# Will this change to a Trainium2 kernel pass its check?

The kernel runs 3 model parts in a row (whispe, codegen350, persimmon) on the 8 cores of one Trainium2 chip. It is written with Tile and Bass and kept as a source tree under src/, which a build step joins into one file. The check builds it, runs it in the instruction-level simulator with the race detector on, and compares the outputs with a reference. The source before the change passes.

## The change

~~~diff
--- a/src/persimmon/config.py
+++ b/src/persimmon/config.py
@@ -3,8 +3,8 @@
 _DOWN = tuple((f"wd3{n}", slice(None), "persimmon_w_down", "(p f) n -> p f n", dict(p=128), (slice(None), slice(2 * n, 2 * n + 2)), (128, 2, 2048)) for n in range(4))
 LOADS = (
     (_UP[0:1], "start", "mlp3"),
-    (_UP[1:2], "start", "mlp3", (("mg", 8),)),
-    (_UP[2:3], "attn1", "mlp3", (("q1_wf", 8), ("q1_fb", 3))),
+    (_UP[1:2], "start", "mlp3"),
+    (_UP[2:3], "attn1", "mlp3", (("q1_wf", 8), ("q1_fb", 3), ("q2_mm", 3))),
     (_UP[3:4], "mlp1", "mlp3", (("ln_x", 4), ("q2_mm", 3))),
     (_DOWN[0:1], "mlp1", "mlp3", (("ln_x", 4), ("q2_mm", 3))),
     (_DOWN[1:2], "qkv2", "mlp3", (("up", 8),)),
--- a/src/schedule/second.py
+++ b/src/schedule/second.py
@@ -15,10 +15,9 @@
     f1.pool_collect(k, 1)
     for j in (1, 0):
         f2.pool_collect(k, j)
-    for q in (10, 11, 12):
+    for q in (10, 11, 12, 13):
         d3.pool(k, q)
     f3.pool_gather(k, 0)
-    d3.pool(k, 13)
 def dve(k):
     own.dve_stats(k, f2.HAND3)
     own.dve_moments(k, f2.HAND3)
@@ -46,10 +45,9 @@
         u3.act_relu(k, tile)
         if tile == 1:
             f2.act_rows(k)
-    for q in (10, 11, 12):
+    for q in (10, 11, 12, 13):
         d3.act(k, q)
     f3.act_rows(k, 0)
-    d3.act(k, 13)
 def pe(k):
     f2.pe_residual(k, 1)
     warm.pe(k, 6, 4)
@@ -70,11 +68,10 @@
         if tile == 1:
             f2.pe_residual(k, 0)
             f2.pe_sum(k, 0)
-    for q in (10, 11, 12):
+    for q in (10, 11, 12, 13):
         d3.pe(k, q)
     f3.pe_residual(k)
     f3.pe_sum(k, 0)
-    d3.pe(k, 13)
 def emit(k, loads):
     stream.issue(k, loads, 15)
     pool(k)
~~~

## Review

The diff moves d3.pool, d3.act and d3.pe of q 13 ahead of the f3 gather, rows and residual in src/schedule/second.py, drops the wait of one weight load and adds a wait to another. What order do the engines follow in that file, and which modules do d3, f2 and f3 name?

~~~text
$ cat -n src/schedule/second.py | sed -n '1,80p'
1	from src.codegen350 import finish as f2
2	from src.codegen350 import mlp as m2
3	from src.common import mlp, stream, warm
4	from src.common import ownnorm as own
5	from src.persimmon import down as d3
6	from src.persimmon import finish as f3
7	from src.persimmon import up as u3
8	from src.schedule.common import end
9	from src.whispe import finish as f1
10	def pool(k):
11	    own.pool_rstd(k, f2.HAND3)
12	    own.pool_gather_halves(k, f2.HAND3, "e6", "nall3")
13	    mlp.pool_part(k, 9, "e51", "land21")
14	    k.pool.wait_ge(k.s["r_e6b"], 16)
15	    f1.pool_collect(k, 1)
16	    for j in (1, 0):
17	        f2.pool_collect(k, j)
18	    for q in (10, 11, 12):
19	        d3.pool(k, q)
20	    f3.pool_gather(k, 0)
21	    d3.pool(k, 13)
22	def dve(k):
23	    own.dve_stats(k, f2.HAND3)
24	    own.dve_moments(k, f2.HAND3)
25	    own.dve_scale(k, f2.HAND3)
26	    own.dve_lift(k, f2.HAND3)
27	    mlp.dve_part(k, 9, m2.PIECES[9][1][1])
28	    f1.dve_rows(k)
29	    for c in range(8):
30	        u3.gain(k, c)
31	    for tile in range(8):
32	        u3.dve_square(k, tile)
33	        if tile == 1:
34	            f2.dve_rows(k)
35	    for q in (10, 11, 12, 13):
36	        d3.dve(k, q)
37	def act(k):
38	    own.act_keep(k, f2.HAND3)
39	    own.act_scale(k, f2.HAND3)
40	    own.act_lift(k, f2.HAND3)
41	    mlp.act_part(k, 9, m2.PIECES[9][1][0])
42	    f1.act_rows(k)
43	    for c in u3.ON_ACT:
44	        u3.act_gain(k, c)
45	    for tile in range(8):
46	        u3.act_relu(k, tile)
47	        if tile == 1:
48	            f2.act_rows(k)
49	    for q in (10, 11, 12):
50	        d3.act(k, q)
51	    f3.act_rows(k, 0)
52	    d3.act(k, 13)
53	def pe(k):
54	    f2.pe_residual(k, 1)
55	    warm.pe(k, 6, 4)
56	    f2.pe_sum(k, 1)
57	    m2.pe_down(k, 9)
58	    k.pe.wait_ge(k.s["da"], 9)
59	    k.pe.wait_ge(k.s["db"], 9)
60	    own.pe_turn(k, f2.HAND3)
61	    k.pe.wait_ge(k.s["da"], 10)
62	    k.pe.wait_ge(k.s["db"], 10)
63	    f1.pe_residual(k, 1)
64	    f1.pe_sum(k, 1)
65	    k.pe.wait_ge(k.s["ln_ea"], 4)
66	    k.pe.wait_ge(k.s["ln_eb"], 4)
67	    warm.pe(k, 7, 1)
68	    for tile in range(8):
69	        u3.pe(k, tile)
70	        if tile == 1:
71	            f2.pe_residual(k, 0)
72	            f2.pe_sum(k, 0)
73	    for q in (10, 11, 12):
74	        d3.pe(k, q)
75	    f3.pe_residual(k)
76	    f3.pe_sum(k, 0)
77	    d3.pe(k, 13)
78	def emit(k, loads):
79	    stream.issue(k, loads, 15)
80	    pool(k)
~~~

Lines 10-80 gave the order on pool, dve, act and pe: dve keeps q 10 to 13 last and has no f3 call there; d3 is src/persimmon/down.py, f3 is src/persimmon/finish.py. From the import on line 5: which waits, increments and tiles do d3.pool, d3.act, d3.pe and d3.dve use for q 13?

~~~text
$ cat -n src/persimmon/down.py | sed -n '1,60p'
1	from src.common import mlp
2	from src.persimmon.config import HIDDEN
3	REMOTE = tuple(f"r_e7{x}" for x in range(4))
4	PIECES = {10: (0, 0, (0, 1)), 11: (1, 0, (2, 3)), 12: (0, 1, (0, 1)), 13: (1, 1, (2, 3))}
5	def pe(k, q):
6	    m, block, banks = PIECES[q]
7	    if q == 10:
8	        k.pe.wait_ge(k.s["y1_a"], 1)
9	        k.pe.wait_ge(k.s["y1_b"], 1)
10	    if q >= 12:
11	        k.pe.wait_ge(k.s["da"], q - 1)
12	        k.pe.wait_ge(k.s["db"], q - 1)
13	    for half in (0, 1):
14	        at = 1024 * block + 512 * half
15	        for f in range(HIDDEN):
16	            if q == 10 and half == 0:
17	                k.pe.wait_ge(k.s["u3_sq"], f + 1)
18	            if q == 10 and half == 0 and f == 6:
19	                k.pe.wait_ge(k.s["w5"], 16)
20	            mm = k.pe.matmul(k.bank[banks[half]][:], k.t["hid3"][:, f, m], k.t[f"wd3{f // 2}"][:, f % 2, at:at + 512], start=f == 0, stop=f == 7)
21	        mm.then_inc(k.s["dn"], 1)
22	def act(k, q):
23	    mlp.act_part(k, q, PIECES[q][2][0])
24	def dve(k, q):
25	    mlp.dve_part(k, q, PIECES[q][2][1])
26	def pool(k, q):
27	    mlp.pool_part(k, q, f"e7{q - 10}", f"land3{q - 10}")
~~~

src/persimmon/down.py showed q 13 writes banks 2 and 3 after da and db reach 12 and increments dn at each half; act, dve and pool call mlp.act_part, dve_part and pool_part of src/common/mlp.py. What do those parts wait for, and which send buffers do they reuse?

~~~text
$ cat -n src/common/mlp.py | sed -n '1,75p'
1	from typing import NamedTuple
2	from src.common.exchange import deal_rows
3	from src.common.types import ACT, ALU
4	AGAIN = {4: 16, 5: 16, 6: 16, 7: 16, 8: 32, 13: 16}
5	SEMS = ("mg", "up", "ge", "dn", "da", "db")
6	class Ffn(NamedTuple):
7	    u: int
8	    tokens: int
9	    hall: str
10	    arrival: tuple
11	    gain: int
12	    bias: int
13	    wu: str
14	    b_up: int
15	    ubanks: tuple
16	    hid: str
17	    wd: str
18	def dve_gain(k, f):
19	    hall, vf = k.t[f.hall], k.t["vf"]
20	    k.dve.wait_ge(k.s["c_vec"], 3)
21	    for c in range(8):
22	        if c % 4 == 0:
23	            k.dve.wait_ge(k.s["r_" + f.arrival[c // 4]], 16)
24	        part = hall[:, :, c, :]
25	        g, b = vf[:, f.gain + c:f.gain + c + 1], vf[:, f.bias + c:f.bias + c + 1]
26	        k.dve.tensor_scalar(part, part, g, b, ALU.mult, ALU.add).then_inc(k.s["mg"], 1)
27	def pe_up(k, f, tile, chunks=range(8)):
28	    bank, col = f.ubanks[tile]
29	    out = k.bank[bank][:, col:col + 8 * f.tokens].rearrange("p (r t) -> p r t", r=8)
30	    for c in chunks:
31	        if tile == 0:
32	            k.pe.wait_ge(k.s["mg"], 8 * f.u + c + 1)
33	        mm = k.pe.matmul(out, k.t[f.wu][:, c, tile::4], k.t[f.hall][:, :, c, :], start=c == 0, stop=c == 7)
34	    if chunks[-1] == 7:
35	        mm.then_inc(k.s["up"], 1)
36	def act_gelu(k, f, tile):
37	    bank, col = f.ubanks[tile]
38	    k.act.wait_ge(k.s["c_vec"], 3)
39	    last = max(i for i in range(4) if f.ubanks[i][0] == bank)
40	    k.act.wait_ge(k.s["up"], 4 * f.u + last + 1)
41	    n = f.tokens // 16
42	    src = k.bank[bank][:, col:col + 8 * f.tokens].rearrange("p (r m i) -> p r m i", r=8, m=n)
43	    dst = k.t[f.hid][:, tile].rearrange("p m (r i) -> p r m i", r=8)
44	    k.act.activation(dst, src, ACT.Gelu_apprx_tanh, bias=k.t["vf"][:, f.b_up + tile:f.b_up + tile + 1]).then_inc(k.s["ge"], 1)
45	def pe_down(k, f, m, banks, extra=None, first=False, halves=(0, 1)):
46	    hid, wd = k.t[f.hid], k.t[f.wd]
47	    for half in halves:
48	        cols, out = slice(512 * half, 512 * half + 512), k.bank[banks[half]][:]
49	        for i in range(4):
50	            if first and half == 0:
51	                k.pe.wait_ge(k.s["ge"], 4 * f.u + i + 1)
52	            mm = k.pe.matmul(out, hid[:, i, m], wd[:, i, cols], start=i == 0, stop=i == 3 and extra is None)
53	        if extra is not None:
54	            mm = k.pe.matmul(out, extra[0], extra[1][:, cols], start=False, stop=True)
55	        mm.then_inc(k.s["dn"], 1)
56	def act_part(k, q, bank):
57	    k.act.wait_ge(k.s["dn"], 2 * q + 1)
58	    if q in AGAIN:
59	        k.act.wait_ge(k.s[f"p{q % 4}"], AGAIN[q])
60	    k.act.copy(k.t[f"part{q % 4}"][:, 0:512], k.bank[bank][:]).then_inc(k.s["da"], 1)
61	def dve_part(k, q, bank):
62	    k.dve.wait_ge(k.s["dn"], 2 * q + 2)
63	    if q in AGAIN:
64	        k.dve.wait_ge(k.s[f"p{q % 4}"], AGAIN[q])
65	    k.dve.tensor_copy(k.t[f"part{q % 4}"][:, 512:1024], k.bank[bank][:]).then_inc(k.s["db"], 1)
66	def pool_part(k, q, name, land):
67	    k.pool.wait_ge(k.s["da"], q + 1)
68	    k.pool.wait_ge(k.s["db"], q + 1)
69	    deal_rows(k, name, k.t[land][:], k.t[f"part{q % 4}"][:], f"p{q % 4}")
~~~

Line 6 of src/schedule/second.py names src/persimmon/finish.py as f3. Which banks, semaphores and tiles do f3.pe_residual, pe_sum, act_rows and pool_gather use, and could they meet banks 2 and 3 or the counts of q 13?

~~~text
$ cat -n src/persimmon/finish.py | sed -n '1,70p'
1	from src.common.exchange import gather
2	SEMS = ("y2_x", "y2_a")
3	REMOTE = ("r_y20", "r_y21")
4	BANK = 4
5	def pe_residual(k):
6	    for n in range(4):
7	        out, cols, half = k.bank[BANK][32 * n:32 * n + 32, :], slice(512 * n, 512 * n + 512), n % 2
8	        k.pe.matmul(out, k.t["ones"][0:1, 0:32], k.t["bd3"][:, cols], start=True, stop=False)
9	        k.pe.matmul(out, k.t["ident"][0:32, 0:32], k.t["y11"][:, 512 * half:512 * half + 512], start=False, stop=False)
10	def pe_sum(k, block):
11	    for m in (0, 1):
12	        x = 2 * block + m
13	        k.pe.wait_ge(k.s[f"r_e7{x}"], 16)
14	        for half in (0, 1):
15	            n = 2 * block + half
16	            sel = k.t["sel"][:, 80 - 16 * m:112 - 16 * m]
17	            mm = k.pe.matmul(k.bank[BANK][32 * n:32 * n + 32, :], sel, k.t[f"land3{x}"][:, 512 * half:512 * half + 512], start=False, stop=m == 1)
18	    mm.then_inc(k.s["y2_x"], 1)
19	def act_rows(k, block):
20	    r = slice(64 * block, 64 * block + 64)
21	    k.act.wait_ge(k.s["y2_x"], block + 1)
22	    k.act.copy(k.t[f"y2{block}"][:], k.bank[BANK][r, :]).then_inc(k.s["y2_a"], 1)
23	def pool_gather(k, block):
24	    k.pool.wait_ge(k.s["y2_a"], block + 1)
25	    gather(k, f"y2{block}", k.t[f"got2{block}"][:], k.t[f"y2{block}"][:])
26	def store(k, n):
27	    out = k.outs[2].rearrange("(c i) (n d) -> n i c d", c=8, n=4)
28	    queue = k.act if n == 3 else k.sp
29	    queue.dma_start(out[n], k.t[f"got2{n // 2}"][32 * (n % 2):32 * (n % 2) + 32])
~~~

src/common/mlp.py lines 4 and 56-69 showed q 13 waits for dn at 27 and 28 and p1 at 16; src/persimmon/finish.py showed bank 4, and block 0 waiting for r_e70 and r_e71. The diff's other file drops the mg wait of the second up load and adds a q2_mm wait to the third. Which tiles and waits does src/persimmon/config.py list?

~~~text
$ cat -n src/persimmon/config.py | sed -n '1,60p'
1	T, OWN, HIDDEN = 256, 32, 8
2	_UP = tuple((f"wu3{n}", slice(None), "persimmon_w_up", "(s p k) n -> s p k n", dict(s=2, p=128), (n // 2, slice(None), slice(4 * (n % 2), 4 * (n % 2) + 4)), (128, 4, 1024)) for n in range(4))
3	_DOWN = tuple((f"wd3{n}", slice(None), "persimmon_w_down", "(p f) n -> p f n", dict(p=128), (slice(None), slice(2 * n, 2 * n + 2)), (128, 2, 2048)) for n in range(4))
4	LOADS = (
5	    (_UP[0:1], "start", "mlp3"),
6	    (_UP[1:2], "start", "mlp3", (("mg", 8),)),
7	    (_UP[2:3], "attn1", "mlp3", (("q1_wf", 8), ("q1_fb", 3))),
8	    (_UP[3:4], "mlp1", "mlp3", (("ln_x", 4), ("q2_mm", 3))),
9	    (_DOWN[0:1], "mlp1", "mlp3", (("ln_x", 4), ("q2_mm", 3))),
10	    (_DOWN[1:2], "qkv2", "mlp3", (("up", 8),)),
11	    (_DOWN[2:3], "qkv2", "mlp3", (("dn", 12),)),
12	    (_DOWN[3:4], "hand3", "mlp3", (("dn", 20), ("u3_gb", 1))),
13	)
~~~

Line 4 of src/common/mlp.py shows q 13 waits for p1 at 16 while q 9 is absent from AGAIN. The diff also drops the mg wait on a load. Where are start, attn1 and mlp3, the p counters and the wu3 tiles handled in src?

~~~text
$ grep -rnE 'wu3|mlp3|"attn1"|"start"|"p[0-3]"|f"p\{|sem_clear|\.clear\(|"q2_mm"|"q1_fb"|"q1_wf"|def (issue|gather|deal_rows)' src
src/common/arena.py:5:STAGES = ("start", "norm1", "qkv1", "attn1", "out1", "mlp1", "hand2", "qkv2", "attn2", "mlp2", "hand3", "mlp3", "end")
src/common/arena.py:10:    first: str = "start"
src/common/stream.py:19:def issue(k, loads, n):
src/common/mlp.py:59:        k.act.wait_ge(k.s[f"p{q % 4}"], AGAIN[q])
src/common/mlp.py:64:        k.dve.wait_ge(k.s[f"p{q % 4}"], AGAIN[q])
src/common/mlp.py:69:    deal_rows(k, name, k.t[land][:], k.t[f"part{q % 4}"][:], f"p{q % 4}")
src/common/plan.py:16:    "vrow0": Place(B + 19 * KB, (1, 18 * 128), BF, "start", "norm1"),
src/common/exchange.py:4:def gather(k, name, dst, src, local="sent"):
src/common/exchange.py:8:def deal_rows(k, name, dst, src, local):
src/common/sems.py:2:PARTS = tuple(f"p{i}" for i in range(4))
src/whispe/config.py:10:    (_QKV, "start", "qkv1"),
src/whispe/config.py:11:    (_WO[:1], "start", "out1"),
src/whispe/config.py:12:    (_WO[1:], "start", "out1"),
src/whispe/config.py:13:    ((("wu1", _ALL, "whispe_w_up", "(p k) n -> p k n", dict(p=128), (), (128, 8, 512)),), "start", "hand2"),
src/whispe/config.py:14:    ((("wd1", _ALL, "whispe_w_down", "(p f) n -> p f n", dict(p=128), (), (128, 4, 1024)),), "start", "hand2"),
src/whispe/plan.py:5:    {f"x{m}": Place(_a + 2 * KB * m, (128, 1024), BF, "start", "norm1") for m in range(6)}
src/whispe/plan.py:6:    | {f"n{m}": Place(_a + 12 * KB + 2 * KB * m, (128, 1024), BF, "start", "norm1") for m in range(3)}
src/whispe/plan.py:8:    | {f"{n}1{h}": Place(_a + 30 * KB + 1536 * i, (128, 768), BF, "start", "attn1")
src/whispe/plan.py:11:        "v1": Place(_a + 36 * KB, (128, 6, 2, 66), BF, "start", "attn1"),
src/whispe/plan.py:12:        "pT10": Place(_a + 38 * KB, (128, 2, 1536), BF, "attn1", "attn1"),
src/whispe/plan.py:13:        "pT11": Place(_a + 44 * KB, (128, 2, 1536), BF, "attn1", "attn1"),
src/whispe/plan.py:14:        "mix1": Place(_a + 50 * KB, (128, 2, 128), BF, "attn1", "attn1"),
src/whispe/plan.py:15:        "n1_st": Place(_a + 51 * KB, (128, 6, 12), F32, "start", "norm1"),
src/whispe/plan.py:16:        "n1_mv": Place(_a + 51 * KB + 288, (128, 6, 2), F32, "start", "norm1"),
src/whispe/plan.py:17:        "n1_ve": Place(_a + 51 * KB + 352, (128, 8), F32, "start", "norm1"),
src/whispe/plan.py:18:        "n1_rs": Place(_a + 51 * KB + 384, (128, 8), F32, "start", "norm1"),
src/whispe/plan.py:19:        "n1_nb": Place(_a + 51 * KB + 576, (128, 8), F32, "start", "norm1"),
src/whispe/plan.py:20:        "qb1": Place(_a + 51 * KB + 608, (128, 2), F32, "start", "qkv1"),
src/whispe/plan.py:21:        "vb1": Place(_a + 51 * KB + 640, (1, 128), BF, "start", "qkv1"),
src/whispe/plan.py:22:        "wf1": Place(_b + 13 * KB, (128, 3, 8, 128), BF, "start", "qkv1"),
src/whispe/plan.py:23:        "a1_mx": Place(_a + 51 * KB + 416, (128, 6, 2, 2), F32, "attn1", "attn1"),
src/whispe/plan.py:24:        "a1_nm": Place(_a + 51 * KB + 512, (128, 6, 2), BF, "attn1", "attn1"),
src/whispe/plan.py:25:        "a1_rc": Place(_a + 51 * KB + 544, (128, 6, 2), F32, "attn1", "attn1"),
src/whispe/plan.py:28:        "mixT10": Place(_b, (128, 8, 64), BF, "attn1", "out1"),
src/whispe/plan.py:29:        "mixT11": Place(_b + 1024, (128, 8, 32), BF, "attn1", "out1"),
src/whispe/plan.py:30:        "mixR10": Place(_b + 1536, (128, 8, 64), BF, "attn1", "out1"),
src/whispe/plan.py:31:        "mixR11": Place(_b + 2560, (128, 8, 32), BF, "attn1", "out1"),
src/whispe/plan.py:32:        "xo": Place(_b + 3 * KB, (96, 1024), BF, "start", "out1"),
src/whispe/fold.py:3:SEMS = ("q1_wf", "q1_fs", "q1_fb")
src/whispe/fold.py:9:        k.dve.tensor_scalar_mul(k.t["wf1"][:, :, c], k.t["wqkv1"][:, :, c], k.t["vf"][:, g + c:g + c + 1]).then_inc(k.s["q1_wf"], 1)
(81 lines in all)
~~~

src/persimmon/config.py lines 6-7 showed wu31 live from start behind mg 8, and wu32 live from attn1 behind q1_wf and q1_fb; the diff adds q2_mm there. The other listing was cut at 40 lines and did not show placements of wu3 tiles. Which lines place the weights, part, land3 and got2 tiles, and define the bases and the loads?

~~~text
$ grep -rnE 'LOADS|wu3|wd3|hall1|"?y2\{|"got2|got2\{|part\{|land3|"hid3|^ *_?[aAbB](, _?[a-zA-Z]+)* = |for _a|_a, _b|_dist|sem_(sub|set|dec|clear)|PARTS|s\[f?"p' src
src/main.py:28:    loads = tuple(stream.Load(*x) for x in c1.LOADS + c2.LOADS + c3.LOADS)
src/common/arena.py:31:    a, b = STAGES.index(first), STAGES.index(last)
src/common/mlp.py:59:        k.act.wait_ge(k.s[f"p{q % 4}"], AGAIN[q])
src/common/mlp.py:60:    k.act.copy(k.t[f"part{q % 4}"][:, 0:512], k.bank[bank][:]).then_inc(k.s["da"], 1)
src/common/mlp.py:64:        k.dve.wait_ge(k.s[f"p{q % 4}"], AGAIN[q])
src/common/mlp.py:65:    k.dve.tensor_copy(k.t[f"part{q % 4}"][:, 512:1024], k.bank[bank][:]).then_inc(k.s["db"], 1)
src/common/mlp.py:69:    deal_rows(k, name, k.t[land][:], k.t[f"part{q % 4}"][:], f"p{q % 4}")
src/common/plan.py:31:} | {f"part{i}": Place(RING + 2 * KB * i, (128, 1024), BF, "mlp1", "end") for i in range(4)}
src/common/sems.py:2:PARTS = tuple(f"p{i}" for i in range(4))
src/common/softmax.py:80:    b = n // 2
src/whispe/config.py:9:LOADS = (
src/whispe/mlp.py:6:    Ffn(0, 64, "hall10", ("e20a", "e20b"), *_VEC, ((0, 0), (1, 0), (2, 0), (3, 0)), "hid10", "wd1"),
src/whispe/mlp.py:7:    Ffn(1, 32, "hall11", ("e21", "e21"), *_VEC, ((2, 0), (2, 256), (3, 0), (3, 256)), "hid11", "wd1"),
src/whispe/plan.py:3:_a, _b = A, B
src/whispe/plan.py:38:        "hall10": Place(_b + 13 * KB, (128, 8, 8, 64), BF, "out1", "mlp1"),
src/whispe/plan.py:39:        "hall11": Place(_b + 21 * KB, (128, 8, 8, 32), BF, "out1", "hand2"),
src/whispe/fold.py:26:        b = COL["whispe_b_" + n]
src/persimmon/down.py:20:            mm = k.pe.matmul(k.bank[banks[half]][:], k.t["hid3"][:, f, m], k.t[f"wd3{f // 2}"][:, f % 2, at:at + 512], start=f == 0, stop=f == 7)
src/persimmon/down.py:27:    mlp.pool_part(k, q, f"e7{q - 10}", f"land3{q - 10}")
src/persimmon/config.py:2:_UP = tuple((f"wu3{n}", slice(None), "persimmon_w_up", "(s p k) n -> s p k n", dict(s=2, p=128), (n // 2, slice(None), slice(4 * (n % 2), 4 * (n % 2) + 4)), (128, 4, 1024)) for n in range(4))
src/persimmon/config.py:3:_DOWN = tuple((f"wd3{n}", slice(None), "persimmon_w_down", "(p f) n -> p f n", dict(p=128), (slice(None), slice(2 * n, 2 * n + 2)), (128, 2, 2048)) for n in range(4))
src/persimmon/config.py:4:LOADS = (
src/persimmon/plan.py:9:    "hid3": Place(B + 15 * KB, (128, 8, 2, 128), BF, "mlp3", "mlp3"),
src/persimmon/plan.py:12:    "got20": Place(B + 28 * KB, (64, 8, 512), BF, "mlp3", "end"),
src/persimmon/plan.py:13:    "got21": Place(A + KB, (64, 8, 512), BF, "hand3", "end"),
src/persimmon/plan.py:14:} | {f"land3{q}": Place(B + 19 * KB + 2 * KB * q, (128, 1024), BF, "mlp3", "mlp3") for q in range(4)}
src/persimmon/up.py:37:        mm = k.pe.matmul(out, k.t[f"wu3{n // 4}"][:, n % 4, tile::HIDDEN], k.t["hT3"][:, n], start=x == 0, stop=x == 15)
src/persimmon/up.py:40:    b = COL["persimmon_b_up"] + tile
src/persimmon/up.py:46:    b = COL["persimmon_b_up"] + tile
src/persimmon/up.py:48:    out = k.t["hid3"][:, tile].rearrange("p m t -> p (m t)")
src/persimmon/finish.py:17:            mm = k.pe.matmul(k.bank[BANK][32 * n:32 * n + 32, :], sel, k.t[f"land3{x}"][:, 512 * half:512 * half + 512], start=False, stop=m == 1)
src/persimmon/finish.py:22:    k.act.copy(k.t[f"y2{block}"][:], k.bank[BANK][r, :]).then_inc(k.s["y2_a"], 1)
src/persimmon/finish.py:25:    gather(k, f"y2{block}", k.t[f"got2{block}"][:], k.t[f"y2{block}"][:])
src/persimmon/finish.py:29:    queue.dma_start(out[n], k.t[f"got2{n // 2}"][32 * (n % 2):32 * (n % 2) + 32])
src/schedule/common.py:7:from src.common.sems import PARTS, RING
src/schedule/common.py:18:LOCAL = RING + PARTS + ("sent", "end1", "end2", "end3") + consts.SEMS + ownnorm.SEMS + mlp.SEMS
src/schedule/ends.py:2:SOONER = "wu30 wu31 wu32 wu33 wd30 wd31 wd32 hid2 mixT2 wd2 wo2"
src/schedule/ends.py:3:ABSENT = "land21 wd33 y10 y11 hT3"
src/schedule/ends.py:6:    "own3 nall3 hT3 lm_st lm_mv lm_ve lm_rs lm_nb lm_n wu30 wu31 wu32 wu33 rl0 rl1 wd30 wd31 wd32 hid3 land30 land31 land32 land33 bd3"
src/schedule/ends.py:8:THIRD = "land32 land33 sel y21 got21"
(53 lines in all)
~~~

The listing showed land3 tiles at B+19 KB plus 2 KB per q, got20 at B+28 KB, part tiles on RING, and name lists with wu31, land32, land33, y21 and got21 in src/schedule/ends.py; it showed no address for wu3 or wd3. What do those lists in ends.py make an engine wait for after d3 and f3?

~~~text
$ cat -n src/schedule/ends.py | sed -n '1,70p'
1	from src.common import arena
2	SOONER = "wu30 wu31 wu32 wu33 wd30 wd31 wd32 hid2 mixT2 wd2 wo2"
3	ABSENT = "land21 wd33 y10 y11 hT3"
4	SECOND = (
5	    "hid2 wd2 wo2 mixT2 land20 land21 land22 land23 sel ones ident bd2 y0 y10 y11 half vf x1h x1l land14 land15 bd1 "
6	    "own3 nall3 hT3 lm_st lm_mv lm_ve lm_rs lm_nb lm_n wu30 wu31 wu32 wu33 rl0 rl1 wd30 wd31 wd32 hid3 land30 land31 land32 land33 bd3"
7	)
8	THIRD = "land32 land33 sel y21 got21"
9	def _tensors(k, names):
10	    return [k.t[n][:] for n in names]
11	def _banks(k, *banks):
12	    return [k.bank[i][:] for i in banks]
13	def _parts(k, values):
14	    return {(k.s[f"p{i}"], v): _tensors(k, [f"part{i}"]) for i, v in values.items()}
15	def first(k, places):
16	    s, skip = k.s, SOONER.split() + ABSENT.split()
17	    names = [n for n in arena.used(places, "start", "mlp2") if n not in skip]
18	    done = {(s["end1"], 4): _tensors(k, names) + _banks(k, 0, 1)}
19	    for slot, value, name in ((8, 16, "wu30"), (9, 16, "wu31"), (0, 64, "wu32"), (1, 32, "wu33"), (2, 32, "wd30"), (3, 32, "wd31"),
20	                              (4, 32, "wd32"), (5, 64, "wo2"), (7, 16, "wd2")):
21	        done[s[f"w{slot}"], value] = _tensors(k, [name])
22	    done |= {(s["ge"], 12): _tensors(k, ["hid2"]), (s["a2_lf"], 4): _tensors(k, ["mixT2"])}
23	    done |= _parts(k, {0: 48, 1: 32, 2: 32, 3: 32})
24	    done[s["p0"], 48] += _banks(k, 2, 3)
25	    done[s["p2"], 32] += _banks(k, 4, 5)
26	    done[s["p3"], 32] += _banks(k, 6, 7)
27	    done |= {(s["sent"], 16 * 9): _tensors(k, ["y0", "own2"]), (s["r_hello"], 16): _tensors(k, ["hello"])}
28	    done |= {(s["r_y00"], 16): [k.d["y00"][:, :]]}
29	    return done
30	def second(k):
31	    s = k.s
32	    done = {(s["end2"], 4): _tensors(k, SECOND.split()) + _banks(k, 0, 1, 2, 3, 5, 6, 7)}
33	    done |= {(s["w5"], 16): _tensors(k, ["wd33"]), (s["y2_a"], 1): _banks(k, 4)}
34	    done |= _parts(k, {0: 16, 1: 32, 2: 16, 3: 16})
35	    done |= {(s["sent"], 16 * 6): _tensors(k, ["y0", "y10", "y11", "y20"])}
36	    for name in ("y01", "y10", "y11"):
37	        done[s["r_" + name], 16] = [k.d[name][:, :]]
38	    done |= {(s["r_y20"], 16): _tensors(k, ["got20"])}
39	    return done
40	def third(k):
41	    s = k.s
42	    done = {(s["end3"], 3): _tensors(k, THIRD.split()) + _banks(k, 4)}
43	    done |= {(s["sent"], 16): _tensors(k, ["y21"]), (s["r_y21"], 16): _tensors(k, ["got21"])}
44	    return done
~~~

src/schedule/ends.py lines 19-35 showed wu31 on w9 at 16, wu32 on w0 at 64, and second() expecting p1 at 32, sent at 96 and y2_a at 1; line 38 gives r_y20. No engine order stands there. stream.issue was met at src/common/stream.py line 19: in which queue order are loads issued, and can the new q2_mm wait block one that q2_mm needs?

~~~text
$ cat -n src/common/stream.py | sed -n '1,60p'
1	from typing import NamedTuple
2	from src.common.arena import SLOT, SLOTS, WEIGHTS, Place
3	from src.common.types import BF
4	class Load(NamedTuple):
5	    parts: tuple
6	    first: str
7	    last: str
8	    credit: tuple = ()
9	def places(loads):
10	    out = {}
11	    for n, load in enumerate(loads):
12	        at = WEIGHTS + SLOT * (n % SLOTS)
13	        for name, *_, shape in load.parts:
14	            if name not in out:
15	                out[name] = Place(at, shape, BF, load.first, load.last)
16	                at += out[name].bytes
17	        assert at <= WEIGHTS + SLOT * (n % SLOTS + 1), n
18	    return out
19	def issue(k, loads, n):
20	    load = loads[n]
21	    for name, value in load.credit:
22	        k.sp.wait_ge(k.s[name], value)
23	    for name, to, source, pattern, sizes, cut, _ in load.parts:
24	        view = k.ins[source].rearrange(pattern, **sizes)
25	        k.sp.dma_start(k.t[name][to], view[cut]).then_inc(k.s[f"w{n % SLOTS}"], 16)
~~~

src/common/stream.py lines 12 and 19-25 showed fixed addresses by load number and waits on the sp queue; lines shown do not give the issue order. The old gather held q 13 behind r_e70 and r_e71, so a remote write to land33 at B+25 KB now goes sooner. Who else lies near B+25 KB, and who increments q2_mm?

~~~text
$ grep -rnE 'Place\(_?[bB]\b|q2_mm|^(A|B|KB|SLOT|SLOTS|WEIGHTS|RING)\b.* = |^_[a-z].* = ' src
src/common/arena.py:4:SLOT, SLOTS = 8 * KB, 10
src/common/plan.py:16:    "vrow0": Place(B + 19 * KB, (1, 18 * 128), BF, "start", "norm1"),
src/common/sems.py:1:RING = tuple(f"w{i}" for i in range(10))
src/common/types.py:6:KB = 1024
src/whispe/plan.py:3:_a, _b = A, B
src/whispe/plan.py:22:        "wf1": Place(_b + 13 * KB, (128, 3, 8, 128), BF, "start", "qkv1"),
src/whispe/plan.py:28:        "mixT10": Place(_b, (128, 8, 64), BF, "attn1", "out1"),
src/whispe/plan.py:29:        "mixT11": Place(_b + 1024, (128, 8, 32), BF, "attn1", "out1"),
src/whispe/plan.py:30:        "mixR10": Place(_b + 1536, (128, 8, 64), BF, "attn1", "out1"),
src/whispe/plan.py:31:        "mixR11": Place(_b + 2560, (128, 8, 32), BF, "attn1", "out1"),
src/whispe/plan.py:32:        "xo": Place(_b + 3 * KB, (96, 1024), BF, "start", "out1"),
src/whispe/plan.py:33:        "x1h": Place(_b + 5 * KB, (96, 1024), BF, "out1", "hand3"),
src/whispe/plan.py:34:        "x1l": Place(_b + 7 * KB, (96, 1024), BF, "out1", "hand3"),
src/whispe/plan.py:35:        "ln_n": Place(_b + 9 * KB, (96, 1024), BF, "out1", "hand2"),
src/whispe/plan.py:36:        "own10": Place(_b + 11 * KB, (128, 8, 64), BF, "out1", "mlp1"),
src/whispe/plan.py:37:        "own11": Place(_b + 12 * KB, (128, 8, 32), BF, "out1", "mlp1"),
src/whispe/plan.py:38:        "hall10": Place(_b + 13 * KB, (128, 8, 8, 64), BF, "out1", "mlp1"),
src/whispe/plan.py:39:        "hall11": Place(_b + 21 * KB, (128, 8, 8, 32), BF, "out1", "hand2"),
src/whispe/plan.py:40:        "hid10": Place(_b + 25 * KB, (128, 4, 4, 128), BF, "mlp1", "mlp1"),
src/whispe/plan.py:41:        "hid11": Place(_b + 29 * KB, (128, 4, 2, 128), BF, "mlp1", "hand2"),
src/whispe/plan.py:42:        "ln_st": Place(_b + 31 * KB, (96, 12), F32, "out1", "hand2"),
src/whispe/plan.py:43:        "ln_mv": Place(_b + 31 * KB + 64, (96, 2), F32, "out1", "hand2"),
src/whispe/plan.py:44:        "ln_ve": Place(_b + 31 * KB + 96, (96, 8), F32, "out1", "hand2"),
src/whispe/plan.py:45:        "ln_rs": Place(_b + 31 * KB + 128, (96, 8), F32, "out1", "hand2"),
src/whispe/plan.py:46:        "ln_nb": Place(_b + 31 * KB + 160, (96, 8), F32, "out1", "hand2"),
src/whispe/plan.py:48:    | {f"land1{q}": Place(_b + 32 * KB + 2 * KB * q, (128, 1024), BF, "mlp1", "hand2" if q < 4 else "hand3") for q in range(6)}
src/persimmon/config.py:8:    (_UP[3:4], "mlp1", "mlp3", (("ln_x", 4), ("q2_mm", 3))),
src/persimmon/config.py:9:    (_DOWN[0:1], "mlp1", "mlp3", (("ln_x", 4), ("q2_mm", 3))),
src/persimmon/plan.py:4:    "own3": Place(B, (128, 8, 32), BF, "hand3", "mlp3"),
src/persimmon/plan.py:5:    "nall3": Place(B + KB, (128, 8, 8, 32), BF, "hand3", "mlp3"),
src/persimmon/plan.py:7:    "rl0": Place(B + 13 * KB, (128, 256), F32, "mlp3", "mlp3"),
src/persimmon/plan.py:8:    "rl1": Place(B + 14 * KB, (128, 256), F32, "mlp3", "mlp3"),
src/persimmon/plan.py:9:    "hid3": Place(B + 15 * KB, (128, 8, 2, 128), BF, "mlp3", "mlp3"),
src/persimmon/plan.py:10:    "y20": Place(B + 27 * KB, (64, 512), BF, "mlp3", "end"),
src/persimmon/plan.py:11:    "y21": Place(B + 36 * KB, (64, 512), BF, "mlp3", "end"),
src/persimmon/plan.py:12:    "got20": Place(B + 28 * KB, (64, 8, 512), BF, "mlp3", "end"),
src/persimmon/plan.py:14:} | {f"land3{q}": Place(B + 19 * KB + 2 * KB * q, (128, 1024), BF, "mlp3", "mlp3") for q in range(4)}
src/codegen350/qkv.py:2:SEMS = ("q2_pad", "q2_mm", "q2_cs", "q2_rt", "q2_ea", "q2_ed", "q2_vt", "q2_vp", "q2_vv")
src/codegen350/qkv.py:18:            mm.then_inc(k.s["q2_mm"], 1)
src/codegen350/qkv.py:22:    k.dve.wait_ge(k.s["q2_mm"], n + 1)
(41 lines in all)
~~~

The listing put hid10 (to mlp1) and land33 (mlp3) at B+25 KB, 10 slots, and q2_mm increments on a matmul of src/codegen350/qkv.py line 18. The order of sp remains, since load 10 now waits for q2_mm at 3. The phase before second.py, by the naming in ends.py, is src/schedule/first.py: where does each queue issue loads there?

~~~text
$ cat -n src/schedule/first.py | sed -n '1,80p'
1	from src.common import consts, stream
2	from src.schedule import layer2, rest1, start1
3	from src.schedule.common import end
4	from src.whispe import norm_in as n1
5	from src.whispe import outproj as o1
6	def sp(k, loads):
7	    for m in (0, 1):
8	        n1.sp_tokens(k, m)
9	    stream.issue(k, loads, 0)
10	    for m in (2, 3, 4, 5):
11	        n1.sp_tokens(k, m)
12	    for n in (1, 2, 3, 4):
13	        stream.issue(k, loads, n)
14	    consts.sp_rows(k)
15	    consts.sp_angles(k)
16	    o1.sp_own_rows(k)
17	    consts.sp_late(k)
18	    for n in range(5, 15):
19	        stream.issue(k, loads, n)
20	def emit(k, loads):
21	    sp(k, loads)
22	    start1.pool(k)
23	    rest1.pool(k)
24	    layer2.pool(k)
25	    start1.act(k)
26	    rest1.act(k)
27	    layer2.act(k)
28	    start1.dve(k)
29	    rest1.dve(k)
30	    layer2.dve(k)
31	    start1.pe(k)
32	    rest1.pe(k)
33	    layer2.pe(k)
34	    end(k, "end1")
~~~

src/schedule/first.py lines 18-19 showed loads 5 to 14 in order on sp, so load 11, which had the q2_mm wait already, follows load 10. Open: what the peers may still read at land33's bytes when q 13 is sent ahead of r_e70 and r_e71. Which placements do the src/codegen350 files give, with which last stages?

~~~text
$ grep -rnE 'Place\(|\bKB\b|credit|LOADS|land2' src/codegen350
src/codegen350/config.py:5:LOADS = (
src/codegen350/plan.py:2:from src.common.types import BF, F32, KB
src/codegen350/plan.py:4:    {f"{n}2{h}": Place(A + 13 * KB + KB * i, (128, 512), BF, "hand2", "attn2") for i, (n, h) in enumerate((n, h) for n in "qk" for h in (0, 1))}
src/codegen350/plan.py:5:    | {n: Place(A + 9 * KB + KB * i, (128, 512), BF, "qkv2", "qkv2") for i, n in enumerate(("qC", "qS", "kC", "kS"))}
src/codegen350/plan.py:6:    | {f"land2{m}": Place(A + 32 * KB + 2 * KB * m, (128, 1024), BF, "mlp2", "hand3") for m in range(4)}
src/codegen350/plan.py:7:    | {f"y1{j}": Place(A + 40 * KB + 2 * KB * j, (32, 1024), BF, "hand3", "end") for j in (0, 1)}
src/codegen350/plan.py:10:    "a2_nm": Place(A + 50 * KB, (128, 4, 2), BF, "attn2", "attn2"),
src/codegen350/plan.py:11:    "a2_rc": Place(A + 50 * KB + 32, (128, 4, 2), F32, "attn2", "attn2"),
src/codegen350/plan.py:12:    "lm_st": Place(A + 44 * KB + 128, (32, 12), F32, "hand3", "hand3"),
src/codegen350/plan.py:13:    "lm_mv": Place(A + 44 * KB + 192, (32, 2), F32, "hand3", "hand3"),
src/codegen350/plan.py:14:    "lm_ve": Place(A + 44 * KB + 224, (32, 8), F32, "hand3", "hand3"),
src/codegen350/plan.py:15:    "lm_rs": Place(A + 44 * KB + 256, (32, 8), F32, "hand3", "hand3"),
src/codegen350/plan.py:16:    "lm_nb": Place(A + 44 * KB + 288, (32, 8), F32, "hand3", "hand3"),
src/codegen350/plan.py:17:    "lm_n": Place(A + 46 * KB, (32, 1024), BF, "hand3", "hand3"),
src/codegen350/plan.py:20:    "own2": Place(A, (128, 8, 64), BF, "hand2", "qkv2"),
src/codegen350/plan.py:21:    "hall2": Place(A + KB, (128, 8, 8, 64), BF, "hand2", "mlp2"),
src/codegen350/plan.py:22:    "vT": Place(A + 17 * KB, (128, 512), BF, "qkv2", "qkv2"),
src/codegen350/plan.py:23:    "v2": Place(A + 18 * KB, (128, 4, 2, 66), BF, "hand2", "attn2"),
src/codegen350/plan.py:24:    "pT20": Place(A + 20 * KB, (128, 2, 896), BF, "attn2", "attn2"),
src/codegen350/plan.py:25:    "pT21": Place(A + 24 * KB, (128, 2, 384), BF, "attn2", "attn2"),
src/codegen350/plan.py:26:    "mix2": Place(A + 26 * KB, (128, 2, 128), BF, "attn2", "attn2"),
src/codegen350/plan.py:27:    "mixT2": Place(A + 27 * KB, (128, 4, 128), BF, "attn2", "mlp2"),
src/codegen350/plan.py:28:    "hid2": Place(A + 28 * KB, (128, 4, 4, 128), BF, "mlp2", "mlp2"),
src/codegen350/finish.py:17:            mm = k.pe.matmul(k.bank[BANKS[j][i]][0:32, :], sel, k.t[f"land2{2 * j + u}"][:, 512 * i:512 * i + 512], start=False, stop=u == 1)
~~~

The codegen350 listing showed land2 and y1 tiles on base A and gave no Place on base B, so nothing printed with a last stage of hand3 shares land33's bytes. The values of A, B and WEIGHTS, the arena check, the exchange code and the end function were not read. Does the check agree that the kernel passes?

## Verdict

1. The change moves d3 q 13 ahead of f3 block 0 on pool, act and pe; wu31 drops mg 8; wu32 gains q2_mm 3.
2. Engine order: pe q 13 waits for da and db at 12, given by q 11 (down.py 10-12); its copies wait for dn at 27 and 28 and p1 at 16, which q 9's send supplies. None of these needs f3, so no cycle appears. q 11's copies still guard banks 2 and 3; f3 uses bank 4.
3. Handover: ends.py 30-38 still expects p1 32, sent 96 and y2_a 1. Bank 4's last act copy precedes y2_a; the moves keep the gather count. The end function was not read.
4. Remote write: the old gather put q 13 behind r_e70 and r_e71, so land33 at B+25 KB now goes earlier. The printed earlier tenant is hid10, last stage mlp1; land2 tiles lie on A. Pool waits for r_e6b first (second.py 14), likely sent by peers after their first phase. exchange.py was unread: open, judged small.
5. sp: first.py 18-19 issues loads in order; load 11 already waited for q2_mm 3, and loads below 10 stay ahead, so wu32 adds no cycle. wu32 keeps its old waits.
6. wu31: stage start, w9 at 16 (ends.py 19), slot 9 of 10, first load there, so mg likely only paced it; the arena check was unread and stays open.
7. The weightiest risk, step 4, likely comes out safe.

Forecast: passes.

## The check

~~~text
tile_stack_whispe_codegen350_persimmon.py: 42 modules, 1776 lines
Relative error of output 0 in the simulator: 3.503e-03
Relative error of output 1 in the simulator: 4.930e-03
Relative error of output 2 in the simulator: 5.715e-03
1 passed
~~~

## What the pass rests on

The check passed with output errors of 3.503e-03, 4.930e-03 and 5.715e-03. Before the change, f3.pe_sum's wait for r_e71 stood ahead of q 13 on pe; now the wait for da and db at 12 in down.py lines 10-12 stands there with no f3 wait ahead. Does the run fail when q 13 alone loses that wait?

In src/persimmon/down.py lines 10-12, q 13 on pe waits for da and db at 12, which the act and dve copies of q 11 out of banks 2 and 3 supply. Since q 13 now follows q 12 directly on pe, f3.pe_sum's wait for r_e71 no longer stands ahead of it. With the wait kept for q 12 alone, pe knows da and db only at 11, so the first matmuls of q 13 should overwrite banks 2 and 3 unordered with the copies of q 11: a data race.

~~~diff
--- a/src/persimmon/down.py
+++ b/src/persimmon/down.py
@@ -7,7 +7,7 @@
     if q == 10:
         k.pe.wait_ge(k.s["y1_a"], 1)
         k.pe.wait_ge(k.s["y1_b"], 1)
-    if q >= 12:
+    if q == 12:
         k.pe.wait_ge(k.s["da"], q - 1)
         k.pe.wait_ge(k.s["db"], q - 1)
     for half in (0, 1):
~~~

The build likely succeeds and the simulator stops with RaceCondition on bank 2 or 3, between a pe matmul of q 13 at down.py line 20 and an act or dve copy of q 11 in src/common/mlp.py.

~~~text
tile_stack_whispe_codegen350_persimmon.py: 42 modules, 1776 lines
E   concourse.bass_interp.WorkerRaceCondition: Worker process crashed during simulation: 1 (exit code 1), 2 (exit code 1), 3 (exit code 1), 4 (exit code 1), 5 (exit code 1), 6 (exit code 1), 7 (exit code 1), 8 (exit code 1)
E   Worker 1 raised bass_rust.PsumBankConflict: PSUM bank conflict (core 0): PE WRITE(bank2) and the earlier Activation READ(bank2) both use PSUM bank 2, partitions 0-31, and nothing orders them: the earlier instruction is Activation instruction #129 and engine PE is only synchronized with Activation instructions through #128. Two engines may not access one 2048-byte PSUM bank within the same 32-partition quadrant at the same time, reads included and whether or not their bytes overlap (here partitions 0-127 on Activation and 0-127 on PE): the bank is one single-ported RAM per partition and the hardware does not arbitrate. On trn2 the NEFF runs to completion and NRT reports TRAINIUM_NC_ERROR_TYPE_PSUM_COLLISION (NRT_EXEC_COMPLETED_WITH_ERR, code 1004), a colliding read can return corrupted data and a colliding Activation or DVE write is mostly dropped; measured for every pairing of a PE write, an Activation read or write and a DVE read or write in one block, clean across quadrants and across banks. Order the two with a semaphore wait, or put them on different banks. (neuron-cc's sched
E   Prior Instruction I-2047 : ACT TensorCopy wait:S[dn]>=23 out=[dt.bfloat16@timed_kernel/part3_123_set:[[1024, 128], [1, 512]]] in=[dt.float32@bank2_set:[[512, 128], [1, 512]]]  update:S[da]++1 layer=timed_kernel
E   Current Instruction I-2396 :  PE Matmult out=[dt.float32@bank2_set:[[512, 128], [1, 512]]] in=[dt.bfloat16@timed_kernel/wd30_139_set+1024:[[4096, 128], [1, 512]], dt.bfloat16@timed_kernel/hid3_233_set+128:[[2048, 128], [1, 128]]] start_tensor_calc=True stop_tensor_calc=False tile_size=(128, 128) tile_position=(0, 0)  layer=timed_kernel
E   Prior READ AP: PhysicalAccessPattern(ap=[[512, 128], [1, 512]], offset=0, dtype=dt.float32, dynamic_ap_info=None, memref='bank2', memsetref='bank2_set', shape_register=None, bass_ap=None)
E   Current WRITE AP: PhysicalAccessPattern(ap=[[512, 128], [1, 512]], offset=0, dtype=dt.float32, dynamic_ap_info=None, memref='bank2', memsetref='bank2_set', shape_register=None, bass_ap=None)
E   Prior Instruction Traceback:
E     File "test_sim_stack_whispe_codegen350_persimmon.py", line 1161, in test_tile_stack_whispe_codegen350_persimmon
E       _rtest()
E     File "test_sim_stack_whispe_codegen350_persimmon.py", line 867, in test_tile_stack_whispe_codegen350_persimmon
E       _ret = tile_stack_whispe_codegen350_persimmon_kernel(tc, ins, outs)
E     File "src/main.py:43, in tile_stack_whispe_codegen350_persimmon_kernel
E       schedule_second__emit(k, loads)
E     File "src/schedule/second.py:78, in schedule_second__emit
E       schedule_second__act(k)
E     File "src/schedule/second.py:49, in schedule_second__act
E       persimmon_down__act(k, q)
E     File "src/persimmon/down.py:23, in persimmon_down__act
E       common_mlp__act_part(k, q, persimmon_down__PIECES[q][2][0])
E     File "src/common/mlp.py:60, in common_mlp__act_part
E       k.act.copy(k.t[f"part{q % 4}"][:, 0:512], k.bank[bank][:]).then_inc(k.s["da"], 1)
E   Current Instruction Traceback:
E     File "test_sim_stack_whispe_codegen350_persimmon.py", line 1161, in test_tile_stack_whispe_codegen350_persimmon
E       _rtest()
E     File "test_sim_stack_whispe_codegen350_persimmon.py", line 867, in test_tile_stack_whispe_codegen350_persimmon
E       _ret = tile_stack_whispe_codegen350_persimmon_kernel(tc, ins, outs)
E     File "src/main.py:43, in tile_stack_whispe_codegen350_persimmon_kernel
E       schedule_second__emit(k, loads)
E     File "src/schedule/second.py:80, in schedule_second__emit
E       schedule_second__pe(k)
E     File "src/schedule/second.py:72, in schedule_second__pe
E       persimmon_down__pe(k, q)
E     File "src/persimmon/down.py:20, in persimmon_down__pe
E       mm = k.pe.matmul(k.bank[banks[half]][:], k.t["hid3"][:, f, m], k.t[f"wd3{f // 2}"][:, f % 2, at:at + 512], start=f == 0, stop=f == 7)
E   (The other workers' errors are in this exception's `raised`, and on stderr.)
1 failed
~~~

## Why

In src/schedule/second.py the change puts d3.pe for q 13 directly after q 12 and ahead of f3.pe_sum. In src/persimmon/down.py, q 13 writes banks 2 and 3, which the q 11 copies on act and dve read; lines 10-12 hold it on pe until da and db reach 12. With that wait kept for q 12 alone, worker 1 raised PsumBankConflict: the pe write of q 13 to bank 2 was unordered with the act copy of q 11. The runs do not isolate da from db, bank 3, the earlier remote write to land33, the mg wait that wu31 lost or the q2_mm wait that wu32 gained; the old order was not run without the wait.

In these runs, q 13's reuse of bank 2 held with the wait for q 11's copies and failed without it.

Read before the verdict: src/schedule/second.py:1-80, src/persimmon/down.py:1-60, src/common/mlp.py:1-75, src/persimmon/finish.py:1-70, src/persimmon/config.py:1-60, src/schedule/ends.py:1-70, src/common/stream.py:1-60, src/schedule/first.py:1-80.
